# Will this change to a Trainium2 kernel pass its check?

The kernel runs 3 model parts in a row (beit, dsv2, gptneo) on the 8 cores of one Trainium2 chip. It is written with Tile and Bass and kept as a source tree under src/, which a build step joins into one file. The check builds it, runs it in the instruction-level simulator with the race detector on, and compares the outputs with a reference. The source before the change passes.

## The change

~~~diff
--- a/src/beit/ffn.py
+++ b/src/beit/ffn.py
@@ -1,4 +1,5 @@
-from src.beit.config import D, KT, MT, place
+from src.beit.config import KT, MT, place
+from src.common import pipes
 from src.common.banks import WIDE
 from src.common.matmul import accumulate
 from src.common.types import ACT
@@ -18,10 +19,7 @@
         for i in (0, 1):
             env.mark(f"beit.up{t}", nc.scalar.activation(hid[:, pair + i, :], ps[:, i, :], ACT.Gelu_apprx_tanh, bias=sb["beit.b_up"][:, pair + i : pair + i + 1]))
 def down(env, t):
-    nc, sb, hid, part = env.nc, env.sb, env.sb[f"beit.hid{t % 2}"], env.sb["beit.part"]
-    for c in range(0, D, 512):
-        ps = env.ps.take(WIDE, (512,))
-        accumulate(nc, ps[:], [(hid[:, m, :], sb["beit.w_down"][:, m, c : c + 512]) for m in range(MT)])
-        env.evac.copy(part[:, t, c : c + 512], ps[:])
-    env.ex.swap(sb["beit.parts"][:, t], part[:, t], "R (S t) n -> S (R t) n")
+    sb, hid, part = env.sb, env.sb[f"beit.hid{t % 2}"], env.sb[f"beit.part{t}"]
+    pipes.rows(env, f"beit_down{t}", part, lambda cols: [(hid[:, m, :], sb["beit.w_down"][:, m, cols]) for m in range(MT)], (hid, sb["beit.w_down"]))
+    env.ex.swap(sb["beit.parts"][:, t], part[:], "R (S t) n -> S (R t) n")
 
--- a/src/beit/finish.py
+++ b/src/beit/finish.py
@@ -16,7 +16,7 @@
     nc, sb, (group, own) = env.nc, env.sb, place(t)
     flat, rows = sb[f"beit.y_flat{t % 2}"], sb[f"beit.y_rows{t % 2}"]
     every = sb["dsv2.hT"][:, :, :, own] if group == 0 else sb["beit.y0_all"][:]
-    nc.vector.tensor_copy(flat[:].rearrange("p j (r t) -> p r j t", r=8), every)
+    env.mark("beit.rows", nc.vector.tensor_copy(flat[:].rearrange("p j (r t) -> p r j t", r=8), every))
     yield
     ps = env.ps.take(TURN, (KT, 128), BF)
     for j in range(KT):
--- a/src/beit/plan.py
+++ b/src/beit/plan.py
@@ -27,7 +27,7 @@
     Buf("beit.w_up", (KT, FF), BF, "start", "dsv2.hand"),
     *(Buf(f"beit.hid{i}", (MT, 128), BF, "beit.ffn", "dsv2.hand") for i in range(2)),
     Buf("beit.w_down", (MT, D), BF, "start", "dsv2.hand"),
-    Buf("beit.part", (TT, D), BF, "beit.ffn", "dsv2.hand"),
+    *(Buf(f"beit.part{t}", (D,), BF, "beit.ffn", "dsv2.hand") for t in range(TT)),
     *(Buf(f"beit.yT{g}", (KT, (b - a) * SHARE), BF, "beit.ffn", "dsv2.norm") for g, (a, b) in enumerate(GROUPS)),
     *(Buf(f"beit.y_flat{i}", (KT, 128), BF, "dsv2.experts", "dsv2.experts") for i in range(2)),
     *(Buf(f"beit.y_rows{i}", (D,), BF, "dsv2.experts", "dsv2.experts") for i in range(2)),
--- a/src/common/env.py
+++ b/src/common/env.py
@@ -2,7 +2,7 @@
 class Env:
     def __init__(self, tc, ins, outs):
         self.tc, self.nc, self.ins, self.outs = tc, tc.nc, ins, outs
-        self.sb = self.ps = self.ex = self.k = self.vec = self.small = self.work = self.evac = self.stream = None
+        self.sb = self.ps = self.ex = self.k = self.vec = self.small = self.work = self.evac = self.pipes = self.stream = None
         self.landing, self.marks = {}, {}
     def mark(self, name, inst):
         self.marks.setdefault(name, inst)
--- a/src/common/order.py
+++ b/src/common/order.py
@@ -3,7 +3,7 @@
     mybir.DependencyInfo(c, mybir.DependencyReason.DATA) for c in (mybir.DependencyClass.Sync, mybir.DependencyClass.NoSync)
 )
 def after(tc, late, early, info=SYNC):
-    tc.add_manual_dep(late, early.ins.name, info)
+    tc.add_manual_dep(late, getattr(early.ins, "name", None) or early.name, info)
 def run(*threads):
     for thread in threads:
         for _ in thread:
--- /dev/null
+++ b/src/common/pipes.py
@@ -0,0 +1,55 @@
+from src.common.banks import WIDE
+from src.common.types import ALU
+SETS = 4
+class Pipes:
+    def __init__(self, tc):
+        self.sets = [[tc.alloc_semaphore(f"pipe{i}_{n}") for n in ("pe", "act", "dve")] for i in range(SETS)]
+        self.turn = 0
+    def take(self):
+        self.turn += 1
+        return self.sets[self.turn % SETS]
+def products(nc, out, pairs):
+    for i, (lhsT, rhs) in enumerate(pairs):
+        last = nc.tensor.matmul(out, lhsT=lhsT, rhs=rhs, start=i == 0, stop=i == len(pairs) - 1)
+    return last
+def whole(tile):
+    return tile[:] if tile.shape[0] == 128 else tile.tensor.ap()
+def rows(env, name, part, pairs, reads, rows=128):
+    nc, (pe, act, dve) = env.nc, env.pipes.take()
+    chunks = [slice(c, c + 512) for c in range(0, part.shape[1], 512)]
+    banks = [env.ps.take(WIDE, (512,), rows=rows) for _ in chunks]
+    listed, read = [*map(whole, (part, *banks))], [*map(whole, reads)]
+    n = len(chunks)
+    with env.tc.tile_critical(name=name, done={(dve, (n + 1) // 2): listed, (act, n // 2): listed, (pe, n): listed + read}):
+        for i, (cols, bank) in enumerate(zip(chunks, banks)):
+            products(nc, bank[:], pairs(cols)).then_inc(pe, 1)
+            engine, copy, done = ((nc.vector, nc.vector.tensor_copy, dve), (nc.scalar, nc.scalar.copy, act))[i % 2]
+            engine.wait_ge(pe, i + 1)
+            copy(part[:, cols], bank[:]).then_inc(done, 1)
+def gated(env, name, hid, sizes, gates, ups, act_func, weights, scratch, reads):
+    nc, (pe, act, dve), count = env.nc, env.pipes.take(), len(sizes)
+    banks = [[env.ps.take(WIDE, (128,)) for _ in range(2)] for _ in range(len(WIDE) // 2)]
+    listed = [*map(whole, (hid, *(t for pair in (*banks, *scratch) for t in pair), *reads))]
+    done = {(pe, 2 * count): listed, (act, count): listed, (dve, 2 * count): listed}
+    with env.tc.tile_critical(name=name, done=done) as section:
+        env.mark(name, section)
+        for m, n in enumerate(sizes):
+            (gate, up), (silu, lifted) = banks[m % len(banks)], scratch[m % len(scratch)]
+            if m >= len(banks):
+                nc.tensor.wait_ge(dve, 2 * (m - len(banks) + 1))
+            products(nc, gate[:n], gates(m)).then_inc(pe, 1)
+            products(nc, up[:n], ups(m)).then_inc(pe, 1)
+            nc.scalar.wait_ge(pe, 2 * m + 1)
+            if m >= len(scratch):
+                nc.scalar.wait_ge(dve, 2 * (m - len(scratch) + 1))
+            nc.scalar.activation(silu[:n], gate[:n], act_func).then_inc(act, 1)
+            nc.vector.wait_ge(pe, 2 * m + 2)
+            weight = weights(m)
+            if weight is None:
+                nc.vector.tensor_copy(lifted[:n], up[:n]).then_inc(dve, 1)
+            else:
+                nc.vector.tensor_tensor(lifted[:n], up[:n], weight[:n], ALU.mult).then_inc(dve, 1)
+            nc.vector.wait_ge(act, m + 1)
+            nc.vector.wait_ge(dve, 2 * m + 1)
+            nc.vector.tensor_tensor(hid[:n, m, :], lifted[:n], silu[:n], ALU.mult).then_inc(dve, 1)
+
--- a/src/common/stream.py
+++ b/src/common/stream.py
@@ -1,6 +1,6 @@
 from typing import NamedTuple
 from src.common.order import after
-RING = 72
+RING = 60
 PIECE = 1024
 BYTES, LIMIT, SMALL = 1 << 19, 3 << 19, 1 << 16
 class Load(NamedTuple):
--- a/src/dsv2/experts.py
+++ b/src/dsv2/experts.py
@@ -1,31 +1,22 @@
-from src.common.banks import WIDE
-from src.common.matmul import accumulate
-from src.common.types import ACT, ALU, SHARE
-from src.dsv2.config import D, EXPERT, HID, KT, MT, TT
+from src.common import pipes
+from src.common.types import ACT, SHARE
+from src.dsv2.config import EXPERT, HID, KT, MT, TT
 SIZES = [min(128, HID - m * 128) for m in range(MT)]
-def up(env, a, columns=range(MT)):
-    nc, sb = env.nc, env.sb
-    here, acts = slice(a * 128, (a + 1) * 128), sb["dsv2.h2T_all"][:, a]
-    for m in columns:
-        n, cols = SIZES[m], slice(m * 128, m * 128 + SIZES[m])
-        ps = env.ps.take(WIDE, (2, 128))
-        for i, w in enumerate((sb["dsv2.w_gate"], sb["dsv2.w_up"])):
-            accumulate(nc, ps[:n, i, :], [(w[:, j, cols], acts[:, :, j, :]) for j in range(KT)])
-        silu = sb[f"dsv2.silu{m % 3}"]
-        env.mark(f"dsv2.up{a}", nc.scalar.activation(silu[:n], ps[:n, 0, :], ACT.Silu))
-        if cols.start < EXPERT:
-            weight = sb["dsv2.gate" if cols.stop <= EXPERT else "dsv2.gate_mixed"]
-            nc.vector.tensor_tensor(silu[:n], silu[:n], weight[:n, here], ALU.mult)
-        nc.vector.tensor_tensor(sb[f"dsv2.hid{a % 2}"][:n, m, :], ps[:n, 1, :], silu[:n], ALU.mult)
-        yield
+def up(env, a):
+    sb, here, acts = env.sb, slice(a * 128, (a + 1) * 128), env.sb["dsv2.h2T_all"][:, a]
+    block = lambda w: lambda m: [(w[:, j, m * 128 : m * 128 + SIZES[m]], acts[:, :, j, :]) for j in range(KT)]
+    def weight(m):
+        if m * 128 >= EXPERT:
+            return None
+        return sb["dsv2.gate" if m * 128 + SIZES[m] <= EXPERT else "dsv2.gate_mixed"][:, here]
+    scratch = [(sb[f"dsv2.silu{i}"], sb[f"dsv2.lifted{i}"]) for i in range(3)]
+    hid, reads = sb[f"dsv2.hid{a % 2}"], [sb[f"dsv2.{n}"] for n in ("h2T_all", "w_gate", "w_up", "gate", "gate_mixed")]
+    pipes.gated(env, f"dsv2_up{a}", hid, SIZES, block(sb["dsv2.w_gate"]), block(sb["dsv2.w_up"]), ACT.Silu, weight, scratch, reads)
+    yield
 def down(env, a):
-    nc, sb = env.nc, env.sb
-    part, hid, w = sb[f"dsv2.part{a % 2}"], sb[f"dsv2.hid{a % 2}"], sb["dsv2.w_down"]
-    for c in range(0, D, 512):
-        ps = env.ps.take(WIDE, (512,))
-        accumulate(nc, ps[:], [(hid[:n, m, :], w[:n, m, c : c + 512]) for m, n in enumerate(SIZES)])
-        env.evac.copy(part[:, c : c + 512], ps[:])
-        yield
+    sb, part, hid, w = env.sb, env.sb[f"dsv2.part{a % 2}"], env.sb[f"dsv2.hid{a % 2}"], env.sb["dsv2.w_down"]
+    pipes.rows(env, f"dsv2_down{a}", part, lambda cols: [(hid[:n, m, :], w[:n, m, cols]) for m, n in enumerate(SIZES)], (hid, w))
+    yield
     if a == TT - 1:
         env.ex.gather(sb["neo.x_parts"][:], part[128 - SHARE :, :], "R t n -> S (R t) n")
     env.ex.swap(sb["dsv2.parts"][:, a], part[:], "R (S t) n -> S (R t) n")
--- a/src/dsv2/plan.py
+++ b/src/dsv2/plan.py
@@ -36,7 +36,7 @@
     Buf("dsv2.gate_mixed", (T,), BF, "beit.qkv", "neo.cache"),
     Buf("dsv2.w_gate", (KT, HID), BF, "beit.attention", "neo.cache"),
     Buf("dsv2.w_up", (KT, HID), BF, "beit.attention", "neo.cache"),
-    *(Buf(f"dsv2.silu{i}", (128,), BF, "dsv2.experts", "neo.attention") for i in range(3)),
+    *(Buf(f"dsv2.{n}{i}", (128,), BF, "dsv2.experts", "neo.attention") for n in ("silu", "lifted") for i in range(3)),
     *(Buf(f"dsv2.hid{i}", (MT, 128), BF, "dsv2.experts", "neo.attention") for i in range(2)),
     Buf("dsv2.w_down", (MT, D), BF, "dsv2.attention", "neo.attention"),
     Buf("dsv2.yT", (TT, KT, SHARE), BF, "dsv2.experts", "end"),
@@ -61,7 +61,7 @@
     gates = ins["dsv2_gates"][:, :].rearrange("t x -> (t x)")
     out.append(Load("dsv2.gate", whole, gates.partition_broadcast(128)))
     out.append(Load("dsv2.gate_mixed", lambda tile: tile[:64, :], gates.partition_broadcast(64)))
-    for n, shared, windows in (("gate", "sg", (("", 0, 16),)), ("up", "su", (("w1", 0, 9), ("w2", 9, 16)))):
+    for n, shared, windows in (("gate", "sg", (("", 0, 16),)), ("up", "su", (("w1", 0, 4), ("w2", 4, 10), ("w3", 10, 16)))):
         for at, a, b in windows:
             for cols, src in ((slice(0, EXPERT), ins[f"dsv2_w_{n}"][0]), (slice(EXPERT, HID), ins[f"dsv2_w_{shared}"][:, :])):
                 out.append(Load(f"dsv2.w_{n}", lambda tile, a=a, b=b, cols=cols: tile[:, a:b, cols], blocks(src)[:, a:b, :], at=at))
--- a/src/dsv2/project.py
+++ b/src/dsv2/project.py
@@ -1,14 +1,10 @@
-from src.common import norms, reduce
-from src.common.banks import WIDE
-from src.common.matmul import accumulate
+from src.common import norms, pipes, reduce
 from src.common.types import ALU, BF, F32, SHARE
 from src.dsv2.config import D, EPS, HEADS, KH, KT, TT
 def run(env, a):
-    nc, sb, part = env.nc, env.sb, env.sb[f"dsv2.part{a % 2}"]
-    for c in range(0, D, 512):
-        ps = env.ps.take(WIDE, (512,))
-        accumulate(nc, ps[:], [(sb["dsv2.mixT"][:, a, h, :], sb["dsv2.w_o"][:, h, c : c + 512]) for h in range(HEADS)])
-        env.evac.copy(part[:, c : c + 512], ps[:])
+    sb, part = env.sb, env.sb[f"dsv2.part{a % 2}"]
+    mix, w = sb["dsv2.mixT"], sb["dsv2.w_o"]
+    pipes.rows(env, f"dsv2_project{a}", part, lambda cols: [(mix[:, a, h, :], w[:, h, cols]) for h in range(HEADS)], (mix, w))
     env.ex.swap(sb["dsv2.parts"][:, a], part[:], "R (S t) n -> S (R t) n")
     yield
 def norm(env, a):
--- a/src/gptneo/project.py
+++ b/src/gptneo/project.py
@@ -1,12 +1,9 @@
-from src.common.matmul import accumulate
-from src.common.banks import WIDE
-from src.gptneo.config import B, D, HEADS
+from src.common import pipes
+from src.gptneo.config import B, HEADS
 def run(env):
-    nc, sb, part = env.nc, env.sb, env.sb["neo.part"]
-    for c in range(0, D, 512):
-        ps = env.ps.take(WIDE, (512,), rows=B)
-        accumulate(nc, ps[:], [(sb["neo.mixT"][:, h * B : (h + 1) * B], sb["neo.w_o"][:, h, c : c + 512]) for h in range(HEADS)])
-        yield
-        env.evac.copy(part[:, c : c + 512], ps[:])
+    sb, part = env.sb, env.sb["neo.part"]
+    mix, w = sb["neo.mixT"], sb["neo.w_o"]
+    pipes.rows(env, "neo_project", part, lambda cols: [(mix[:, h * B : (h + 1) * B], w[:, h, cols]) for h in range(HEADS)], (mix, w), B)
     env.ex.gather(sb["neo.parts"][:], part[:], "R t n -> S (R t) n")
+    yield
 
--- a/src/main.py
+++ b/src/main.py
@@ -8,6 +8,7 @@
 from src.common.env import Env
 from src.common.evac import Evac
 from src.common.exchange import Exchange
+from src.common.pipes import Pipes
 from src.common.stream import Stream
 from src.common.vectors import Vectors
 from src.dsv2 import config as dsv2_config
@@ -24,7 +25,7 @@
         env.small = stack.enter_context(tc.sbuf_pool(name="small", bufs=2))
         env.work = stack.enter_context(tc.sbuf_pool(name="work", bufs=1))
         env.ps = Banks(stack.enter_context(tc.psum_pool(name="banks", bufs=1)))
-        env.ex, env.evac = Exchange(tc), Evac(tc.nc)
+        env.ex, env.evac, env.pipes = Exchange(tc), Evac(tc.nc), Pipes(tc)
         env.vec = Vectors(env, {"beit": beit_config.VECTORS, "dsv2": dsv2_config.VECTORS, "neo": neo_config.VECTORS})
         env.stream = Stream(env, [*beit_plan.loads(env), *dsv2_plan.loads(env), *neo_plan.loads(env)])
         env.k = consts.Consts(tc.nc, env.sb)
--- a/src/schedule.py
+++ b/src/schedule.py
@@ -83,14 +83,15 @@
         env.tc.no_sync_barrier()
         env.phase("dsv2.experts")
         run_all(neo_cache.run(env))
-        U = lambda a, *columns: dsv2_experts.up(env, a, *columns)
+        U = lambda a: dsv2_experts.up(env, a)
         D, F = (lambda a: dsv2_experts.down(env, a)), (lambda a: dsv2_finish.run(env, a))
         run_all(U(0))
         rows = lambda t: beit_finish.output(env, t)
-        weave(D(0), chain(rows(1), rows(3)), chain(rows(2), rows(0)))
-        env.phase("neo.cache", env.marks["dsv2.up0"])
+        run_all(D(0))
+        weave(chain(rows(1), rows(3)), chain(rows(2), rows(0)))
+        env.phase("neo.cache", env.marks["beit.rows"])
         run_all(U(1), U(2), D(2))
-        norms.load_tables(env, env.marks["dsv2.up2.last"])
+        norms.load_tables(env, env.marks["dsv2_up2"])
         run_all(D(1), F(0))
         weave(neo_norm.run(env), F(2))
         env.phase("neo.attention")
~~~

## Review

The change adds tile_critical sections with manual semaphores, new tiles, a smaller RING and other phase marks. What does src/common/stream.py do with RING, with a Load's piece sizes and with the marks handed to issue?

~~~text
$ cat -n src/common/stream.py | sed -n '1,64p'
1	from typing import NamedTuple
2	from src.common.order import after
3	RING = 72
4	PIECE = 1024
5	BYTES, LIMIT, SMALL = 1 << 19, 3 << 19, 1 << 16
6	class Load(NamedTuple):
7	    buf: str
8	    dst: object
9	    src: object
10	    queue: str = "sync"
11	    at: str = ""
12	class Piece(NamedTuple):
13	    buf: str
14	    dst: object
15	    src: object
16	    queue: str
17	    bytes: int
18	def cut(load, tile):
19	    dst, n = load.dst(tile), load.src.shape[-1]
20	    k = next(k for k in range(min(n, PIECE), 0, -1) if n % k == 0)
21	    out = []
22	    for c in range(0, n, k):
23	        to, of = dst[..., c : c + k], load.src[..., c : c + k]
24	        rows = max(1, BYTES // (256 * k)) if len(to.shape) == 3 else 1
25	        for j in range(0, to.shape[1], rows) if len(to.shape) == 3 else (None,):
26	            part = slice(j, min(j + rows, to.shape[1])) if j is not None else None
27	            cut_to, cut_of = (to, of) if part is None else (to[:, part], of[:, part])
28	            size = 2
29	            for s in cut_to.shape:
30	                size *= s
31	            out.append(Piece(load.buf, cut_to, cut_of, load.queue, size))
32	    return out
33	class Stream:
34	    def __init__(self, env, loads):
35	        self.env, self.waiting, self.turn = env, {}, 0
36	        self.sems = [env.tc.alloc_semaphore(f"stream{i}") for i in range(RING)]
37	        for load in loads:
38	            self.waiting.setdefault(load.at or env.sb.bufs[load.buf].first, []).append(load)
39	    def issue(self, stage, gate=None):
40	        loads = self.waiting.pop(stage, ())
41	        if not loads:
42	            return
43	        groups = {}
44	        for i, p in enumerate(p for load in loads for p in cut(load, self.env.sb[load.buf])):
45	            groups.setdefault((p.buf, i if p.bytes > SMALL else None), []).append(p)
46	        assert len(groups) <= RING, f"{stage}: {len(groups)} groups"
47	        sems = {key: self.sems[(self.turn + i) % RING] for i, key in enumerate(groups)}
48	        self.turn += len(groups)
49	        done = {(sems[key], 16 * len(pieces)): [self.env.sb[key[0]][:]] for key, pieces in groups.items()}
50	        with self.env.tc.tile_critical(name=f"stream_{stage.replace('.', '_')}", done=done) as section:
51	            self._start(groups, sems, stage != "start")
52	        if gate is not None:
53	            after(self.env.tc, section, gate)
54	    def _start(self, groups, sems, limit):
55	        nc, flying = self.env.nc, []
56	        for key, pieces in groups.items():
57	            size = sum(p.bytes for p in pieces)
58	            while flying and limit and sum(s for s, _, _ in flying) + size > LIMIT:
59	                _, sem, value = flying.pop(0)
60	                nc.sync.wait_ge(sem, value)
61	            for p in pieces:
62	                getattr(nc, p.queue).dma_start(p.dst, p.src).then_inc(sems[key], 16)
63	            if pieces[0].queue == "sync":
64	                flying.append((size, sems[key], 16 * len(pieces)))
~~~

The print shows stream.py reusing its semaphores by a turn counter and passing done. Which banks do WIDE and the other names of src/common/banks.py cover, and how does take hand out a bank tile?

~~~text
$ grep -rnE . src/common/banks.py
1:from src.common.types import F32, P
2:BANK = 2048
3:WIDE = (0, 1, 2, 7)
4:TURN = (3, 4)
5:SMALL = (5, 6)
6:class Banks:
7:    def __init__(self, pool):
8:        self.pool, self.count, self.turn = pool, 0, {}
9:    def take(self, ring, shape, dtype=F32, rows=P):
10:        i = self.turn.get(ring, 0)
11:        self.turn[ring] = (i + 1) % len(ring)
12:        self.count += 1
13:        label = f"bank{ring[i]}_{self.count}"
14:        return self.pool.tile([rows, *shape], dtype, name=label, tag=label, offset=ring[i] * BANK)
~~~

What do after, run, weave, chain and pipeline in src/common/order.py do, since threads now yield in other places?

~~~text
$ grep -rnE . src/common/order.py
1:from concourse import mybir
2:SYNC, LATER = (
3:    mybir.DependencyInfo(c, mybir.DependencyReason.DATA) for c in (mybir.DependencyClass.Sync, mybir.DependencyClass.NoSync)
4:)
5:def after(tc, late, early, info=SYNC):
6:    tc.add_manual_dep(late, early.ins.name, info)
7:def run(*threads):
8:    for thread in threads:
9:        for _ in thread:
10:            pass
11:def pipeline(threads, lag=1):
12:    active, threads, step = [], list(threads), 0
13:    while active or threads:
14:        if threads and step % lag == 0:
15:            active.insert(0, threads.pop(0))
16:        active = [t for t in active if next(t, active) is not active]
17:        step += 1
18:def weave(*threads):
19:    active = list(threads)
20:    while active:
21:        active = [t for t in active if next(t, active) is not active]
22:def chain(*threads):
23:    for thread in threads:
24:        yield from thread
~~~

Where in docs/ is done= for tile_critical explained?

~~~text
$ grep -rnE 'tile_critical|done=|critical section' docs
(library or docs, not printed)
~~~

The grep named docs/trainium-docs/programming-models/02-tile.md, with hits on critical sections between line 118 and line 160 and others around line 324. What do lines 112 to 175 require of a body with done= and of its waits?

~~~text
$ cat -n docs/trainium-docs/programming-models/02-tile.md | sed -n '112,176p'
(library or docs, not printed)
~~~

By 02-tile.md line 153, with done= Tile lets a body instruction wait for what came before on its tensors, and lets code behind the section that depends on what the body did with a listed tile wait for that tile's value; by line 157 the wait_ge values of the body on a listed semaphore are raised by the count it had on entry. Lines 118 and 169 leave the order inside the body to the kernel. Open hazards: bank rotation, RING against the groups, marks, the inner waits. Which dsv2 lines take banks, yield, or name marks?

~~~text
$ grep -rnE 'ps\.take\(|yield|marks?[\(\[]|^D, |^[A-Z, ]+ = |after\(' src/dsv2
src/dsv2/experts.py:5:SIZES = [min(128, HID - m * 128) for m in range(MT)]
src/dsv2/experts.py:11:        ps = env.ps.take(WIDE, (2, 128))
src/dsv2/experts.py:15:        env.mark(f"dsv2.up{a}", nc.scalar.activation(silu[:n], ps[:n, 0, :], ACT.Silu))
src/dsv2/experts.py:20:        yield
src/dsv2/experts.py:25:        ps = env.ps.take(WIDE, (512,))
src/dsv2/experts.py:28:        yield
src/dsv2/query.py:11:    banks = [env.ps.take(WIDE, (T,)) for _ in range(HEADS + 1)]
src/dsv2/query.py:17:    yield
src/dsv2/query.py:18:    turned = env.ps.take(SMALL, (T,))
src/dsv2/config.py:2:T, D, HALF = 384, 2048, 1024
src/dsv2/config.py:3:HEADS, NOPE, ROPE, DV, LORA = 2, 128, 64, 128, 512
src/dsv2/config.py:4:QW, KVW, LIFTW = HEADS * (NOPE + ROPE), LORA + ROPE, HEADS * (NOPE + DV)
src/dsv2/config.py:5:EXPERT, SHARED = 704, 176
src/dsv2/config.py:6:HID = EXPERT + SHARED
src/dsv2/config.py:7:TT, KH, KT, KL, MT = T // 128, HALF // 128, D // 128, LORA // 128, 7
src/dsv2/config.py:8:OWN = 48
src/dsv2/config.py:9:EPS = 1e-6
src/dsv2/config.py:10:SCALE = 0.093819419
src/dsv2/config.py:11:SPEC = {
src/dsv2/config.py:16:VECTORS = [("g_a", "dsv2_g_a", 2 * KH), ("g_c", "dsv2_g_c", KL), ("g_m", "dsv2_g_m", KT)]
src/dsv2/hand.py:6:KEY, NORM = KL, KL + 1
src/dsv2/hand.py:7:BLOCKS = KL + 3
src/dsv2/hand.py:18:    yield
src/dsv2/hand.py:19:    ps = env.ps.take(TURN, (KL + 1, OWN))
src/dsv2/hand.py:31:    yield
src/dsv2/hand.py:42:    ps = env.ps.take(SMALL, (2, OWN))
src/dsv2/project.py:9:        ps = env.ps.take(WIDE, (512,))
src/dsv2/project.py:13:    yield
src/dsv2/project.py:23:    yield
src/dsv2/plan.py:7:BUFS = [
src/dsv2/plan.py:49:HANDED = ("dsv2.hT", "dsv2.latT")
src/dsv2/plan.py:50:LANDING = ("dsv2.parts", "dsv2.h2T_all")
src/dsv2/fold.py:19:        ps = env.ps.take(TURN, (T,), BF)
src/dsv2/fold.py:24:        ps = env.ps.take(TURN, (OWN,), BF)
src/dsv2/lift.py:13:        env.mark("dsv2.lift", copy(out, lat[:, :, :KL, a * SHARE : (a + 1) * SHARE]))
src/dsv2/lift.py:15:    yield
src/dsv2/lift.py:17:        ps = env.ps.take(WIDE, (T,))
src/dsv2/lift.py:21:        ps = env.ps.take(WIDE, (HEADS * DV,))
src/dsv2/finish.py:10:    yield
src/dsv2/finish.py:12:        turned = env.ps.take(TURN, (1024,), BF, SHARE)
(44 lines in all)
~~~

The dsv2 lines show D of 2048, hence four chunks per rows section, MT of 7, WIDE taken in query.py 11 and lift.py 17 and 21, and no bank or yield printed for attention.py in the 40 lines shown. Does src/dsv2/attention.py hold a WIDE bank across a yield while another block's project takes four?

~~~text
$ cat -n src/dsv2/attention.py | sed -n '1,24p'
1	from src.common import softmax, turn
2	from src.common.banks import SMALL, WIDE
3	from src.common.matmul import accumulate
4	from src.dsv2.config import HEADS, ROPE, T, TT
5	def run(env, a):
6	    nc, sb, pT = env.nc, env.sb, env.sb[f"dsv2.pT{a % 2}"]
7	    here, n = slice(a * 128, (a + 1) * 128), (a + 1) * 128
8	    ps = [sb[f"dsv2.p{2 * (a % 2) + h}"] for h in range(HEADS)]
9	    for h in range(HEADS):
10	        lanes = slice(h * ROPE, (h + 1) * ROPE)
11	        s = env.ps.take(WIDE, (T,))
12	        nc.tensor.matmul(s[:, :n], lhsT=sb["dsv2.qT"][:, h, here], rhs=sb["dsv2.kT"][:, h, :n], start=True, stop=False)
13	        nc.tensor.matmul(s[:, :n], lhsT=sb["dsv2.q_rotT"][lanes, here], rhs=sb["dsv2.k_rotT"][lanes, :n], start=False, stop=False)
14	        nc.tensor.matmul(s[:, here], lhsT=env.k["eye"], rhs=env.k["mask"], start=False, stop=True)
15	        softmax.rows(env, ps[h][:, :n], s[:, :n])
16	    yield
17	    for h in range(HEADS):
18	        turned = turn.blocks(env, ps[h], a + 1)
19	        env.evac.copy(pT[:, h, : a + 1], turned[:])
20	    yield
21	    mix = env.ps.take(SMALL, (HEADS, 128))
22	    for h in range(HEADS):
23	        accumulate(nc, mix[:, h, :], [(sb["dsv2.v"][:, r, h * 128 : (h + 1) * 128], pT[:, h, r, :]) for r in range(a + 1)])
24	    env.evac.copy(sb["dsv2.mixT"][:, a], mix[:])
~~~

dsv2/attention.py takes its WIDE tile in line 11 and hands it to softmax.rows in line 15, before the yield of line 16, so those lines hold no WIDE bank across a yield. In beit/ffn.py, does up read its bank before down takes its own, and on what does the number of 512-column chunks hang?

~~~text
$ cat -n src/beit/ffn.py | sed -n '1,27p'
1	from src.beit.config import D, KT, MT, place
2	from src.common.banks import WIDE
3	from src.common.matmul import accumulate
4	from src.common.types import ACT
5	def run(env, t):
6	    up(env, t)
7	    yield
8	    down(env, t)
9	def up(env, t):
10	    nc, sb, hid = env.nc, env.sb, env.sb[f"beit.hid{t % 2}"]
11	    group, own = place(t)
12	    acts = sb[f"beit.h2T_all{group}"]
13	    for pair in range(0, MT, 2):
14	        ps = env.ps.take(WIDE, (2, 128))
15	        for i in (0, 1):
16	            cols = slice((pair + i) * 128, (pair + i + 1) * 128)
17	            accumulate(nc, ps[:, i, :], [(sb["beit.w_up"][:, j, cols], acts[:, :, j, own]) for j in range(KT)])
18	        for i in (0, 1):
19	            env.mark(f"beit.up{t}", nc.scalar.activation(hid[:, pair + i, :], ps[:, i, :], ACT.Gelu_apprx_tanh, bias=sb["beit.b_up"][:, pair + i : pair + i + 1]))
20	def down(env, t):
21	    nc, sb, hid, part = env.nc, env.sb, env.sb[f"beit.hid{t % 2}"], env.sb["beit.part"]
22	    for c in range(0, D, 512):
23	        ps = env.ps.take(WIDE, (512,))
24	        accumulate(nc, ps[:], [(hid[:, m, :], sb["beit.w_down"][:, m, c : c + 512]) for m in range(MT)])
25	        env.evac.copy(part[:, t, c : c + 512], ps[:])
26	    env.ex.swap(sb["beit.parts"][:, t], part[:, t], "R (S t) n -> S (R t) n")
~~~

beit/ffn.py lines 14 to 19 read each bank in up before the yield of line 7, so down finds no WIDE tile held there; the chunk count hangs on D of beit, which those lines did not show. Which dsv2 loads fall to each stage, so that groups can be set against RING of 60?

~~~text
$ cat -n src/dsv2/plan.py | sed -n '1,76p'
1	from src.common import vectors
2	from src.common.arena import Buf
3	from src.common.stream import Load
4	from src.common.types import BF, F32, SHARE
5	from src.dsv2.hand import BLOCKS
6	from src.dsv2.config import D, EXPERT, HEADS, HID, KH, KL, KT, KVW, LIFTW, MT, OWN, QW, SHARED, T, TT, VECTORS
7	BUFS = [
8	    *vectors.bufs("dsv2", VECTORS, "dsv2.norm", "beit.qkv"),
9	    Buf("dsv2.w_q", (2, KH, QW), BF, "beit.qkv", "beit.ffn"),
10	    Buf("dsv2.w_kv", (2, KH, KVW), BF, "beit.qkv", "dsv2.hand"),
11	    Buf("dsv2.wf_q", (KH, QW), BF, "beit.ffn", "dsv2.attention"),
12	    *(Buf(f"dsv2.{n}", (TT, 32), BF, "beit.qkv", "beit.ffn") for n in ("cos", "sin")),
13	    *(Buf(f"dsv2.{n}_own", (32,), BF, "start", "beit.ffn", OWN) for n in ("cos", "sin")),
14	    Buf("dsv2.wide", (TT, 128), BF, "beit.ffn", "beit.ffn"),
15	    *(Buf(f"dsv2.{n}T", (T,), BF, "beit.ffn", "dsv2.attention") for n in ("cos", "sin")),
16	    *(Buf(f"dsv2.{n}_ownT", (OWN,), BF, "beit.ffn", "dsv2.hand") for n in ("cos", "sin")),
17	    Buf("dsv2.latT_own", (BLOCKS, OWN), BF, "dsv2.hand", "dsv2.attention"),
18	    Buf("dsv2.qT", (HEADS, T), BF, "dsv2.attention", "dsv2.attention"),
19	    Buf("dsv2.q_raw", (T,), BF, "dsv2.attention", "dsv2.attention"),
20	    Buf("dsv2.q_norm", (T,), F32, "dsv2.attention", "dsv2.attention"),
21	    Buf("dsv2.q_sin", (T,), F32, "dsv2.attention", "dsv2.attention"),
22	    Buf("dsv2.q_rotT", (T,), BF, "dsv2.attention", "dsv2.attention"),
23	    Buf("dsv2.w_lift", (KL, LIFTW), BF, "beit.qkv", "dsv2.attention"),
24	    Buf("dsv2.lat_flat", (KL, T), BF, "dsv2.attention", "dsv2.attention"),
25	    Buf("dsv2.kT", (HEADS, T), BF, "dsv2.attention", "dsv2.attention"),
26	    Buf("dsv2.k_rotT", (T,), BF, "dsv2.attention", "dsv2.attention"),
27	    Buf("dsv2.v", (TT, 256), BF, "dsv2.attention", "dsv2.attention"),
28	    *(Buf(f"dsv2.p{i}", (T,), BF, "dsv2.attention", "dsv2.attention") for i in range(4)),
29	    *(Buf(f"dsv2.pT{i}", (HEADS, TT, 128), BF, "dsv2.attention", "dsv2.attention") for i in range(2)),
30	    Buf("dsv2.mixT", (TT, HEADS, 128), BF, "dsv2.attention", "dsv2.attention"),
31	    Buf("dsv2.w_o", (2, D), BF, "beit.qkv", "dsv2.attention"),
32	    *(Buf(f"dsv2.part{i}", (D,), BF, "dsv2.attention", "neo.attention") for i in range(2)),
33	    Buf("dsv2.x2T", (TT, KT, SHARE), F32, "dsv2.norm", "end"),
34	    Buf("dsv2.h2T", (TT, KT, SHARE), BF, "dsv2.norm", "dsv2.experts"),
35	    Buf("dsv2.gate", (T,), BF, "beit.qkv", "neo.cache"),
36	    Buf("dsv2.gate_mixed", (T,), BF, "beit.qkv", "neo.cache"),
37	    Buf("dsv2.w_gate", (KT, HID), BF, "beit.attention", "neo.cache"),
38	    Buf("dsv2.w_up", (KT, HID), BF, "beit.attention", "neo.cache"),
39	    *(Buf(f"dsv2.silu{i}", (128,), BF, "dsv2.experts", "neo.attention") for i in range(3)),
40	    *(Buf(f"dsv2.hid{i}", (MT, 128), BF, "dsv2.experts", "neo.attention") for i in range(2)),
41	    Buf("dsv2.w_down", (MT, D), BF, "dsv2.attention", "neo.attention"),
42	    Buf("dsv2.yT", (TT, KT, SHARE), BF, "dsv2.experts", "end"),
43	    Buf("dsv2.y_rows", (D,), BF, "dsv2.experts", "end", SHARE),
44	    Buf("dsv2.hT", (8, KH, OWN), BF, "beit.qkv", "dsv2.experts"),
45	    Buf("dsv2.latT", (8, BLOCKS, OWN), BF, "beit.qkv", "dsv2.attention"),
46	    Buf("dsv2.parts", (TT, D), BF, "dsv2.attention", "end"),
47	    Buf("dsv2.h2T_all", (TT, 8, KT, SHARE), BF, "dsv2.attention", "neo.cache"),
48	]
49	HANDED = ("dsv2.hT", "dsv2.latT")
50	LANDING = ("dsv2.parts", "dsv2.h2T_all")
51	def loads(env):
52	    ins = env.ins
53	    whole = lambda tile: tile[:]
54	    blocks = lambda ap: ap.rearrange("(j p) n -> p j n", p=128)
55	    halves = lambda ap: ap.rearrange("(h j p) n -> p h j n", h=2, p=128)
56	    out = vectors.loads("dsv2", VECTORS, ins)
57	    out += [Load(f"dsv2.{n}", whole, ins[f"dsv2_{n}"][:, :].rearrange("(a p) c -> p a c", p=128)) for n in ("cos", "sin")]
58	    out += [Load(f"dsv2.w_{n}", lambda tile, h=h: tile[:, h], halves(ins[f"dsv2_w_{n}"][:, :])[:, h]) for n in ("kv", "q") for h in (0, 1)]
59	    out.append(Load("dsv2.w_lift", whole, blocks(ins["dsv2_w_lift"][:, :])))
60	    out.append(Load("dsv2.w_o", whole, blocks(ins["dsv2_w_o"][:, :])))
61	    gates = ins["dsv2_gates"][:, :].rearrange("t x -> (t x)")
62	    out.append(Load("dsv2.gate", whole, gates.partition_broadcast(128)))
63	    out.append(Load("dsv2.gate_mixed", lambda tile: tile[:64, :], gates.partition_broadcast(64)))
64	    for n, shared, windows in (("gate", "sg", (("", 0, 16),)), ("up", "su", (("w1", 0, 9), ("w2", 9, 16)))):
65	        for at, a, b in windows:
66	            for cols, src in ((slice(0, EXPERT), ins[f"dsv2_w_{n}"][0]), (slice(EXPERT, HID), ins[f"dsv2_w_{shared}"][:, :])):
67	                out.append(Load(f"dsv2.w_{n}", lambda tile, a=a, b=b, cols=cols: tile[:, a:b, cols], blocks(src)[:, a:b, :], at=at))
68	    down, shared, full = ins["dsv2_w_down"][0], ins["dsv2_w_sd"][:, :], EXPERT // 128
69	    late = {"at": "w3"}
70	    out.append(Load("dsv2.w_down", lambda tile: tile[:, :full, :], blocks(down[: full * 128]), **late))
71	    out.append(Load("dsv2.w_down", lambda tile: tile[:64, full, :], down[full * 128 :], **late))
72	    out.append(Load("dsv2.w_down", lambda tile: tile[64:, full, :], shared[:64], **late))
73	    out.append(Load("dsv2.w_down", lambda tile: tile[: SHARED - 64, full + 1, :], shared[64:], **late))
74	    return out
75	def own_loads(env):
76	    return [(f"dsv2.{n}_own", TT, env.ins[f"dsv2_{n}"][:, :].rearrange("(a s t) c -> s a t c", a=TT, s=8)) for n in ("cos", "sin")]
~~~

In dsv2/plan.py, by lines 64 to 73 and stream.cut, w3 now gets 3+1 pieces of w_up and 12 of w_down, so 16 groups there; dsv2.hT lasts through dsv2.experts (line 44). Open next is the manual dependency from the table load onto the section dsv2_up2. What do lines 1 to 57 of src/common/norms.py do with the mark in load_tables?

~~~text
$ cat -n src/common/norms.py | sed -n '1,57p'
1	from src.common.banks import SMALL
2	from src.common.matmul import accumulate
3	from src.common.order import LATER, after
4	from src.common.types import ACT, ALU, BF, F32
5	CHUNK = 512
6	def rsqrt(env, v, shape, scale=1.0, eps=0.0):
7	    out = env.small.tile([128, *shape], F32, name="rsqrt")
8	    env.nc.scalar.activation(out[:], v, ACT.Ln, bias=eps, scale=scale)
9	    env.nc.scalar.activation(out[:], out[:], ACT.Exp, scale=-0.5)
10	    return out
11	def rows_mean_rstd(env, x, width, eps):
12	    nc, n = env.nc, width // CHUNK
13	    both, parts = env.small.tile([128, 2], F32, name="both"), env.small.tile([128, n, 6], F32, name="parts")
14	    for c in range(n):
15	        nc.vector.bn_stats(out=parts[:, c, :], in_=x[:, c * CHUNK : (c + 1) * CHUNK])
16	    nc.vector.bn_aggr(out=both[:], in_=parts[:])
17	    return both[:, 0:1], rsqrt(env, both[:, 1:2], (1,), eps=eps)[:]
18	def rows_mean_rstd_act(env, x, junk, width, eps):
19	    nc = env.nc
20	    total, mean, minus, square = (env.small.tile([128, 1], F32, name=f"act_{n}") for n in ("total", "mean", "minus", "square"))
21	    nc.scalar.activation(junk, x, ACT.Identity, accum_out=total[:])
22	    nc.vector.tensor_scalar(mean[:], total[:], 1.0 / width, None, ALU.mult)
23	    nc.vector.tensor_scalar(minus[:], total[:], -1.0 / width, None, ALU.mult)
24	    nc.scalar.activation(junk, x, ACT.Square, bias=minus[:], accum_out=square[:])
25	    return mean[:], rsqrt(env, square[:], (1,), 1.0 / width, eps)[:]
26	def column_means(env, x):
27	    _, blocks, n = x.shape
28	    ps = env.ps.take(SMALL, (n,))
29	    accumulate(env.nc, ps[:], [(env.k["mean"], x[:, j, :]) for j in range(blocks)])
30	    return ps[:]
31	def squares(env, x):
32	    sq = env.small.tile([128, *x.shape[1:]], BF, name="squares")
33	    env.nc.scalar.activation(sq[:], x, ACT.Square)
34	    return sq[:]
35	def load_tables(env, behind=None):
36	    load = env.nc.scalar.preload_act_table_set("natural_log_exp_and_others")
37	    if behind is not None:
38	        after(env.tc, load.ins, behind, LATER)
39	def columns_layer_norm(env, out, x, bf, eps, gain, bias=None):
40	    nc, (_, blocks, n) = env.nc, x.shape
41	    over = lambda t: t.unsqueeze(1).to_broadcast([128, blocks, n])
42	    mean, ratio = column_means(env, bf), 1024 / (128 * blocks)
43	    if ratio != 1:
44	        scaled = env.small.tile([128, n], F32, name="mean")
45	        nc.vector.tensor_scalar(scaled[:], mean, ratio, None, ALU.mult)
46	        mean = scaled[:]
47	    c = env.work.tile([128, blocks, n], F32, name="centered")
48	    nc.vector.tensor_tensor(c[:], x, over(mean), ALU.subtract)
49	    sq = squares(env, c[:])
50	    nc.vector.tensor_tensor(c[:], c[:], gain, ALU.mult)
51	    yield
52	    rstd = rsqrt(env, column_means(env, sq), (n,), ratio, eps)
53	    if bias is None:
54	        nc.vector.tensor_tensor(out, c[:], over(rstd[:]), ALU.mult)
55	    else:
56	        nc.vector.tensor_tensor(c[:], c[:], over(rstd[:]), ALU.mult)
57	        nc.vector.tensor_tensor(out, c[:], bias, ALU.add)
~~~

norms.py lines 35 to 38 show a NoSync dependency of the table load on the mark, which is now a section object instead of an activation. Left open are also the beit and neo D. Which lines define them?

~~~text
$ grep -rnE '^[A-Z][A-Z, ]* = |sbuf_pool|Arena\(|alloc_semaphore|marks\[|^VECTORS|\.part\b|neo_project|beit\.part"' src
src/main.py:23:        env.sb = Arena(stack.enter_context(tc.sbuf_pool(name="arena", bufs=1)), bufs, schedule.PHASES)
src/main.py:24:        env.small = stack.enter_context(tc.sbuf_pool(name="small", bufs=2))
src/main.py:25:        env.work = stack.enter_context(tc.sbuf_pool(name="work", bufs=1))
src/gptneo/config.py:2:B, D, HEADS, DH, PAST = 16, 2048, 2, 128, 128
src/gptneo/config.py:3:KT = D // 128
src/gptneo/config.py:4:PAIRS = HEADS * B
src/gptneo/config.py:5:EPS, SCALE = 1e-5, 0.0884
src/gptneo/config.py:6:SPEC = {
src/gptneo/config.py:10:VECTORS = [("g_a", "gptneo_g_a", KT), ("b_a", "gptneo_b_a", KT)]
src/gptneo/project.py:5:    nc, sb, part = env.nc, env.sb, env.sb["neo.part"]
src/gptneo/plan.py:6:BUFS = [
src/gptneo/plan.py:25:    Buf("neo.part", (D,), BF, "neo.attention", "end", B),
src/gptneo/plan.py:32:LANDING = ("neo.res", "neo.x_parts", "neo.parts")
src/schedule.py:27:from src.gptneo import project as neo_project
src/schedule.py:29:PHASES = [
src/schedule.py:51:        env.stream.issue("w1", env.marks["beit.project0"])
src/schedule.py:63:        env.stream.issue("w2", env.marks["beit.up1"])
src/schedule.py:65:        norms.load_tables(env, env.marks["beit.up0.last"])
src/schedule.py:78:        env.stream.issue("w3", env.marks["dsv2.lift"])
src/schedule.py:91:        env.phase("neo.cache", env.marks["dsv2.up0"])
src/schedule.py:93:        norms.load_tables(env, env.marks["dsv2.up2.last"])
src/schedule.py:97:        run_all(neo_qkv.run(env), F(1), neo_attention.run(env), neo_project.run(env), neo_finish.base(env), neo_finish.run(env))
src/common/arena.py:4:ALIGN = 64
src/common/banks.py:2:BANK = 2048
src/common/banks.py:3:WIDE = (0, 1, 2, 7)
src/common/banks.py:4:TURN = (3, 4)
src/common/banks.py:5:SMALL = (5, 6)
src/common/stream.py:3:RING = 72
src/common/stream.py:4:PIECE = 1024
src/common/stream.py:5:BYTES, LIMIT, SMALL = 1 << 19, 3 << 19, 1 << 16
src/common/stream.py:36:        self.sems = [env.tc.alloc_semaphore(f"stream{i}") for i in range(RING)]
src/common/order.py:2:SYNC, LATER = (
src/common/consts.py:3:COLS = {"eye": P, "flip": P, "turn": P, "mask": P, "ones": P, "mean": P, "fold": 16, "twin": P, "twin_turn": P}
src/common/consts.py:4:NEVER = -(2.0**100)
src/common/consts.py:5:BUFS = [Buf("const.all", (sum(COLS.values()),), BF, "start", "end"), Buf("const.wide", (P + 1,), F32, "start", "neo.attention"), Buf("const.idle", (512,), BF, "start", "end")]
src/common/env.py:9:        self.marks[f"{name}.last"] = inst
src/common/types.py:2:BF = mybir.dt.bfloat16
src/common/types.py:4:ACT = mybir.ActivationFunctionType
src/common/types.py:5:ALU = mybir.AluOpType
src/common/types.py:6:AX = mybir.AxisListType
(86 lines in all)
~~~

That list shows neo D of 2048 and B of 16, and was cut before beit/config.py, so beit D stays unprinted. Left is after(), whose file imports mybir: does an Instruction, hence the section, carry ins and name?

~~~text
$ grep -rnE '^class (Instruction|BassTileCriticalSection)\b|def ins\(|^    ins\b|^    name\b|def name\(' lib/concourse/mybir.pyi
(library or docs, not printed)
~~~

mybir.pyi lines 676 to 697 give Instruction a name and a sequence ins, so after() falls back to the section's name. The orders in pipes.py close on the printed lines; beit D and the stage counts of start and beit.qkv stay partly open. Does the changed kernel pass the check?

## Verdict

1. The change moves dsv2's up, the down of beit and dsv2, and the project of dsv2 and gptneo into sections with done=, where 02-tile.md lines 118 and 169 leave the inner order to the kernel; Tile ordered these accesses before and still orders them at the edges.
2. rows: dsv2 and neo D is 2048, so four chunks meet four WIDE banks, and each copy waits for pe i+1. beit D was not printed: open, likely smaller.
3. gated: PE's wait for dve 2(m-1) covers both readers of bank m-2; Act's wait for dve 2(m-2) covers silu m-3; DVE waits for pe 2m+2, act m+1 and its own 2m+1. Totals 14, 7, 14 match done.
4. Shared sets: Tile adds the entry count and holds increments for the previous section, by line 157.
5. Held banks: dsv2/attention.py lines 11 to 16 and beit/ffn.py lines 14 to 19 keep no WIDE tile over a yield, judging by where it is passed.
6. Stream: w3 has 16 groups; start and beit.qkv were not fully counted against 60, open but likely below.
7. Gates: a section has name and ins (mybir.pyi 688, 697), and beit.rows is traced before neo.cache; dsv2.hT lives through dsv2.experts.
8. The heaviest risk, the inner order of gated, comes out closed.

Forecast: passes.

## The check

~~~text
tile_stack_beit_dsv2_gptneo.py: 45 modules, 1336 lines
Relative error of output 0 in the simulator: 3.436e-03
Relative error of output 1 in the simulator: 5.923e-03
Relative error of output 2 in the simulator: 6.467e-03
1 passed
~~~

## What the pass rests on

The verdict run passed, with relative errors of 3.4e-03 to 6.5e-03, so the open counts and memory did not fire. The heaviest risk was the inner order of gated in src/common/pipes.py, where two bank pairs serve seven blocks. Does the race detector report the reuse once PE no longer waits for dve there?

In gated, two pairs of PSUM banks serve seven blocks. Before block m, from block 2 on, PE waits for dve to reach 2(m-1), which shows that DVE finished the last product of block m-2, and hence that Act's Silu on the gate bank and DVE's read of the up bank are over. Between the instructions of the section Tile adds no wait (02-tile.md line 118). Without that wait PE may start the next accumulation in those banks while nothing orders it behind the two readers, so the run should stop with a data race on a bank.

~~~diff
--- a/src/common/pipes.py
+++ b/src/common/pipes.py
@@ -35,8 +35,6 @@
         env.mark(name, section)
         for m, n in enumerate(sizes):
             (gate, up), (silu, lifted) = banks[m % len(banks)], scratch[m % len(scratch)]
-            if m >= len(banks):
-                nc.tensor.wait_ge(dve, 2 * (m - len(banks) + 1))
             products(nc, gate[:n], gates(m)).then_inc(pe, 1)
             products(nc, up[:n], ups(m)).then_inc(pe, 1)
             nc.scalar.wait_ge(pe, 2 * m + 1)
~~~

Data race: the build should succeed, then the race detector should raise RaceCondition between a PE matmul of section dsv2_up0 writing a WIDE bank and the Act or DVE read of block m-2.

~~~text
tile_stack_beit_dsv2_gptneo.py: 45 modules, 1334 lines
E   concourse.bass_interp.WorkerRaceCondition: Worker process crashed during simulation: 1 (exit code 1), 2 (exit code 1), 3 (exit code 1), 4 (exit code 1), 5 (exit code 1), 6 (exit code 1), 7 (exit code 1), 8 (exit code 1)
E   Worker 1 raised bass_rust.PsumBankConflict: PSUM bank conflict (core 0): PE WRITE(bank1_123_2017) and the earlier Activation READ(bank1_123_2017) both use PSUM bank 1, partitions 0-31, and nothing orders them: the earlier instruction is Activation instruction #103 and engine PE is only synchronized with Activation instructions through #102. Two engines may not access one 2048-byte PSUM bank within the same 32-partition quadrant at the same time, reads included and whether or not their bytes overlap (here partitions 0-127 on Activation and 0-127 on PE): the bank is one single-ported RAM per partition and the hardware does not arbitrate. On trn2 the NEFF runs to completion and NRT reports TRAINIUM_NC_ERROR_TYPE_PSUM_COLLISION (NRT_EXEC_COMPLETED_WITH_ERR, code 1004), a colliding read can return corrupted data and a colliding Activation or DVE write is mostly dropped; measured for every pairing of a PE write, an Activation read or write and a DVE read or write in one block, clean across quadrants and across banks. Order the two with a semaphore wait, or put them on different banks. 
E   Prior Instruction I-2056 : ACT Activation wait:S[stream30]>=16 out=[dt.bfloat16@dsv2_silu0_2010_set:[[128, 128], [1, 128]]] in=[dt.float32@bank1_123_2017_set:[[128, 128], [1, 128]], 0, 1, 0] func=ActivationFunctionType.Silu  update:S[pipe0_act]++1 layer=timed_kernel
E   Current Instruction I-2101 :  PE Matmult out=[dt.float32@bank1_123_2017_set:[[128, 128], [1, 128]]] in=[dt.bfloat16@dsv2_h2T_all_1492_set:[[6144, 128], [256, 8], [1, 16]], dt.bfloat16@dsv2_w_gate_452_set+256:[[14080, 128], [1, 128]]] start_tensor_calc=True stop_tensor_calc=False tile_size=(128, 128) tile_position=(0, 0)  layer=timed_kernel
E   Prior READ AP: PhysicalAccessPattern(ap=[[128, 128], [1, 128]], offset=0, dtype=dt.float32, dynamic_ap_info=None, memref='bank1_123_2017', memsetref='bank1_123_2017_set', shape_register=None, bass_ap=None)
E   Current WRITE AP: PhysicalAccessPattern(ap=[[128, 128], [1, 128]], offset=0, dtype=dt.float32, dynamic_ap_info=None, memref='bank1_123_2017', memsetref='bank1_123_2017_set', shape_register=None, bass_ap=None)
E   Prior Instruction Traceback:
E     File "test_sim_stack_beit_dsv2_gptneo.py", line 1161, in test_tile_stack_beit_dsv2_gptneo
E       _rtest()
E     File "test_sim_stack_beit_dsv2_gptneo.py", line 867, in test_tile_stack_beit_dsv2_gptneo
E       _ret = tile_stack_beit_dsv2_gptneo_kernel(tc, ins, outs)
E     File "src/main.py:32, in tile_stack_beit_dsv2_gptneo_kernel
E       schedule__run(env)
E     File "src/schedule.py:102, in schedule__run
E       schedule__second_half(env)
E     File "src/schedule.py:88, in schedule__second_half
E       common_order__run(U(0))
E     File "src/common/order.py:9, in common_order__run
E       for _ in thread:
E     File "src/dsv2/experts.py:14, in dsv2_experts__up
E       common_pipes__gated(env, f"dsv2_up{a}", hid, dsv2_experts__SIZES, block(sb["dsv2.w_gate"]), block(sb["dsv2.w_up"]), common_types__ACT.Silu, weight, scratch, reads)
E     File "src/common/pipes.py:43, in common_pipes__gated
E       nc.scalar.activation(silu[:n], gate[:n], act_func).then_inc(act, 1)
E   Current Instruction Traceback:
E     File "test_sim_stack_beit_dsv2_gptneo.py", line 1161, in test_tile_stack_beit_dsv2_gptneo
E       _rtest()
E     File "test_sim_stack_beit_dsv2_gptneo.py", line 867, in test_tile_stack_beit_dsv2_gptneo
E       _ret = tile_stack_beit_dsv2_gptneo_kernel(tc, ins, outs)
E     File "src/main.py:32, in tile_stack_beit_dsv2_gptneo_kernel
E       schedule__run(env)
E     File "src/schedule.py:102, in schedule__run
E       schedule__second_half(env)
E     File "src/schedule.py:88, in schedule__second_half
E       common_order__run(U(0))
E     File "src/common/order.py:9, in common_order__run
E       for _ in thread:
E     File "src/dsv2/experts.py:14, in dsv2_experts__up
E       common_pipes__gated(env, f"dsv2_up{a}", hid, dsv2_experts__SIZES, block(sb["dsv2.w_gate"]), block(sb["dsv2.w_up"]), common_types__ACT.Silu, weight, scratch, reads)
E     File "src/common/pipes.py:38, in common_pipes__gated
E       common_pipes__products(nc, gate[:n], gates(m)).then_inc(pe, 1)
E     File "src/common/pipes.py:13, in common_pipes__products
E       last = nc.tensor.matmul(out, lhsT=lhsT, rhs=rhs, start=i == 0, stop=i == len(pairs) - 1)
E   (The other workers' errors are in this exception's `raised`, and on stderr.)
1 failed
~~~

## Why

In `gated` in src/common/pipes.py, seven blocks share two pairs of PSUM banks inside a tile_critical section, and Tile adds no waits between the instructions of such a body (02-tile.md line 118). From block 2 on, PE waits there for the section's dve semaphore to reach 2(m-1), the count of block m-2's last product, which itself waited for Act's Silu. The changed kernel passed with this wait. With the wait alone taken out, worker 1 raised PsumBankConflict on bank1_123_2017: nothing ordered PE's matmul write behind Act's earlier Silu read. The runs do not isolate DVE's read of the up bank, the other waits, the shared semaphore sets, RING or the new gates.

In these runs, reusing a PSUM bank held where PE's new write was ordered behind the earlier readers, and failed where that order was removed.

Read before the verdict: src/common/stream.py:1-64, docs/trainium-docs/programming-models/02-tile.md:112-176, src/dsv2/attention.py:1-24, src/beit/ffn.py:1-27, src/dsv2/plan.py:1-76, src/common/norms.py:1-57.
